# Will this change to a Trainium2 kernel pass its check?

The kernel runs 3 model parts in a row (olmo, olmoed, whisper) on the 8 cores of one Trainium2 chip. It is written with Tile and Bass and kept as a source tree under src/, which a build step joins into one file. The check builds it, runs it in the instruction-level simulator with the race detector on, and compares the outputs with a reference. The source before the change passes.

## The change

~~~diff
--- a/src/common/boxes.py
+++ b/src/common/boxes.py
@@ -1,11 +1,10 @@
 from src.common.types import BF, F32, P
 SHARED = {
-    "mixes0": (0, 256), "parts0": (0, 256), "wh_mixes1": (0, 192), "wh_out": (0, 160),
-    "mixes1": (1, 256), "parts1": (1, 256), "wh_rows1": (1, 160),
-    "ys0": (2, 256), "mixes": (2, 256), "wh_mixes2": (2, 192), "wh_hids2": (1, 96),
+    "mixes0": (0, 256), "parts0": (0, 256), "x2T": (0, 256), "wh_mixes1": (0, 192), "wh_out": (0, 160),
+    "mixes1": (1, 256), "parts1": (1, 256), "wh_rows1": (1, 160), "wh_hids2": (1, 96),
+    "ys0": (2, 256), "mixes": (2, 256), "wh_in": (2, 160), "wh_mixes2": (2, 192), "wh_hids1": (2, 192),
     "ys1": (3, 256), "x1s": (3, 256), "wh_rows2": (3, 160),
     "hT": (4, 256), "parts": (4, 256), "wh_hids0": (4, 192),
-    "x2T": (5, 256), "wh_in": (5, 160), "wh_hids1": (5, 192),
 }
 BOX = 2048
 STATS = {"qk_stats0": 2, "qk_stats1": 2, "qk_stats": 2, "y_sums0": 1, "y_sums1": 1, "y_sums": 1, "wh_stats1": 6, "wh_stats2": 6}
--- a/src/common/gated.py
+++ b/src/common/gated.py
@@ -11,10 +11,10 @@
     for w in (gate, up):
         acc.append(k.ps("mm", [P, 512]))
         yield from product(k, acc[-1][:], ((hT(kt), w(kt)) for kt in range(16)))
-    th, a, hid = k.sb("th", [P, 512]), k.sb("ga", [P, 512]), k.sb("hid_rows", [P, 512], BF)
+    th, hid = k.sb("th", [P, 512]), k.sb("hid_rows", [P, 512], BF)
     nc.scalar.activation(th[:], acc[0][:], ACT.Tanh, scale=0.5)
-    nc.vector.scalar_tensor_tensor(a[:], th[:], 1.0, acc[0][:], ALU.add, ALU.mult)
-    nc.vector.scalar_tensor_tensor(hid[:], a[:], half, acc[1][:], ALU.mult, ALU.mult)
+    nc.vector.scalar_tensor_tensor(th[:], th[:], 1.0, acc[0][:], ALU.add, ALU.mult)
+    nc.vector.scalar_tensor_tensor(hid[:], th[:], half, acc[1][:], ALU.mult, ALU.mult)
     return hid
 def flip_hidden(k, out, hid):
     tr = k.ps("tr", [P, 8, P], BF)
--- a/src/common/plan.py
+++ b/src/common/plan.py
@@ -31,14 +31,12 @@
 y_rows 256 olmo.join olmoed.join 2
 own_cols 512 olmo.mlp olmoed.experts
 th 2048 olmo.mlp olmoed.experts
-ga 2048 olmo.mlp olmoed.experts
 hid_rows 1024 olmo.mlp olmoed.experts 2
 box0 4096 all.first all.last
 box1 4096 all.first all.last
 box2 4096 all.first all.last
 box3 4096 all.first all.last
 box4 4096 all.first all.last
-box5 4096 all.first all.last
 qk_stats0 64 all.first all.last
 qk_stats1 64 all.first all.last
 qk_stats 64 all.first all.last
--- a/src/olmo/buffers.py
+++ b/src/olmo/buffers.py
@@ -37,11 +37,11 @@
 y_sum1 32 proj1 mlp
 scaled 1024 join mlp 2
 x1T0 4096 join join1
-x1T1 4096 mlp olmoed.join
+x1T1 4096 mlp olmoed.enter
 hid0 2048 mlp finish
-hid1 2048 mlp olmoed.join
+hid1 2048 mlp olmoed.enter
 part0 4096 mlp olmoed.enter
-part1 4096 olmoed.qkv olmoed.experts
+part1 4096 finish olmoed.experts
 x1_own0 512 mlp finish
 x1_own1 512 mlp olmoed.finish
 z_part 32 finish olmoed.finish 2
--- a/src/olmo/finish.py
+++ b/src/olmo/finish.py
@@ -1,13 +1,13 @@
 from src.common.norms import chunk_total, inverse_root
 from src.common.owners import summed
 from src.common.types import ALU, BF, P
-def finish(k, ch, x1, gain):
+def finish(k, ch, x1, gain, fill=0):
     nc = k.nc
     z = summed(k, k.exchange.receive(f"parts{ch.tb}"))
     k.marks[f"parts{ch.tb}"] = k.last_matmul
-    k.fill(1000)
+    k.fill(fill)
     total = chunk_total(k, "z", z)
-    k.fill(1000)
+    k.fill(fill)
     root = inverse_root(k, "z", total, 1, 2048, ch.cfg.eps)
     t, x2 = k.sb("z_scaled", [P, 256]), k.sb(f"x2_own{ch.tb}", [P, 256], BF)
     nc.vector.scalar_tensor_tensor(t[:], z, root[:], gain[:], ALU.mult, ALU.mult)
--- a/src/olmoed/enter.py
+++ b/src/olmoed/enter.py
@@ -4,7 +4,7 @@
 def send_input(k, cfg, x, gain):
     nc = k.nc
     total = chunk_total(k, "in", x[:])
-    k.fill(1000)
+    k.fill(1500)
     root = inverse_root(k, "in", total, 1, 2048, cfg.eps)
     h = k.sb("h_own", [P, 256], BF)
     nc.vector.scalar_tensor_tensor(h[:], x[:], root[:], gain[:], ALU.mult, ALU.mult)
--- a/src/olmoed/experts.py
+++ b/src/olmoed/experts.py
@@ -1,7 +1,7 @@
 from src.common.gated import flip_hidden, gated, partial_sums, send_piece
 from src.common.slots import cut
 from src.common.types import ALU, BF, P
-FILL = 180
+FILL = 120
 def block(k, which, e):
     w = [cut(k.stream.get(f"olmoed_{which}{e}{h}"), 8, 512) for h in range(2)]
     return lambda kt: w[kt // 8][:, kt % 8]
--- a/src/schedule.py
+++ b/src/schedule.py
@@ -83,13 +83,14 @@
     with k.stage("olmo", "mlp"):
         gated.run(m0.block(0))
         m1 = mlp.Mlp(k, c1, join.join(k, c1, xT[1]))
-        k.filler.add("mlp1", m1.rest(m1.block(0), m1.block(1), m1.down()))
+        k.filler.add("mlp1", m1.rest(m1.block(1), m1.down()))
         own = [own_rows(k, f"x1_own{m.ch.tb}", m.x1T) for m in (m0, m1)]
+        gated.run(m1.block(0))
         gated.run(m0.block(1))
         gated.run(m0.down())
     with k.stage("olmo", "finish"):
         k.fill(5000)
-        x2 = finish.finish(k, c0, own[0], gain)
+        x2 = finish.finish(k, c0, own[0], gain, fill=1500)
         k.stream.run(2, after=k.marks["parts0"])
         return x2, m1, lambda: second_block(k, c1, own[1], gain)
 def second_block(k, ch, own, gain):
@@ -103,7 +104,7 @@
         spread_rows(k, gain[:], small["g_a"][:])
         e_enter.send_input(k, OLMOED, x2, gain)
         tables = make_tables(k, OLMOED, small["gain"], small["turn"])
-        k.fill(5000)
+        k.filler.finish("mlp1")
         hT = e_enter.receive_input(k)
         h = lambda kt: hT[:, kt]
         k.stream.run(2, after=k.marks["hT"])
@@ -116,6 +117,7 @@
         e_enter.send_raw(k, x2)
         v = values(k, c, h, w["v"])
         qT, kT = flip_both(k, c, tq, tk)
+        add_memory()
         k.fill(3000)
     with k.stage("olmoed", "attend"):
         attend(k, c, [qT], [kT], [v], rows)
@@ -126,14 +128,13 @@
         e_join.send_residual(k, c, project_out(k, c, w["o"]))
         k.stream.forget("olmoed_o")
         k.stream.run(1, after=k.marks["mixes"])
-        k.filler.finish("mlp1")
+        k.fill(6000)
     with k.stage("olmoed", "join"):
         x1T, h2T = e_join.join(k, c, small["g_m"])
         k.stream.run(10, after=k.marks["y_sums"])
     with k.stage("olmoed", "experts"):
         m1.send_all()
         k.exchange.gather("y0_rows0", x2[:], ROWS, j=8, i=16)
-        add_memory()
         experts.experts(k, OLMOED, h2T, small["gates_bf"], {2: second})
         x1_own = own_rows(k, "x1_own", x1T)
     with k.stage("olmoed", "finish"):
@@ -176,8 +177,8 @@
 def plan_stream(k, small):
     olmo_plan.plan(k, OLMO, small["olmo"])
     olmoed_plan.plan_attention(k)
+    whisper_plan.plan_memory(k, WHISPER)
     olmoed_plan.plan_products(k, range(4))
-    whisper_plan.plan_memory(k, WHISPER)
     olmoed_plan.plan_sums(k, range(4))
     whisper_plan.plan_rest(k, WHISPER)
 def run(tc, ins, outs):
--- a/src/whisper/buffers.py
+++ b/src/whisper/buffers.py
@@ -5,9 +5,9 @@
 wh_up_bias 32 all.first all.last
 wh_first_gain 512 all.first enter
 wh_first_bias 512 all.first enter
-wh_keys 9216 olmoed.experts cross
-wh_values 4704 olmoed.experts cross
-wh_memT 7680 olmoed.experts selfout
+wh_keys 9216 olmoed.qkv cross
+wh_values 4704 olmoed.qkv cross
+wh_memT 7680 olmoed.qkv selfout
 wh_rows_gain 512 enter enter
 wh_rows_bias 512 enter enter
 valid 32 enter enter
~~~

## Review

Nothing has been printed yet besides the change, which moves the shared box tensors, buffer lifetimes, filler work and the weight stream order. What is the stage order in schedule.py, and where do mlp1, add_memory and the fills stand?

~~~text
$ cat -n src/schedule.py | sed -n '50,129p'
50	        h1 = lambda kt: xT[1][:, kt]
51	        stat = [k.sb(f"qk_stat{tb}", [P, 2]) for tb in range(2)]
52	        rows = k.sb("k_rows", [P, 2 * P])
53	        tq = qkv.turned(k, c0, 0, qkv.project(k, h0, w["q"]), stat[0], tables)
54	        tk = qkv.turned(k, c0, 1, qkv.project(k, h0, w["k"]), stat[0], tables)
55	        qkv.send_stat(k, c0, stat[0])
56	        xT.append(enter.flip_prompt(k, small["olmo"]["x"][1], 1))
57	        q1 = qkv.project(k, h1, w["q"])
58	        qT, kT = zip(flip_both(k, c0, tq, tk))
59	        k1 = qkv.project(k, h1, w["k"])
60	    with k.stage("olmo", "qkv1"):
61	        tq, tk = qkv.turned(k, c1, 0, q1, stat[1], tables), qkv.turned(k, c1, 1, k1, stat[1], tables)
62	        qkv.send_stat(k, c1, stat[1])
63	        v = [values(k, c0, h0, w["v"])]
64	    with k.stage("olmo", "attend"):
65	        attend(k, c0, qT, kT, v, rows)
66	        w["o"] = cut(k.stream.get("olmo_o"), 16, 256)
67	    with k.stage("olmo", "attend1"):
68	        q1T, k1T = flip_both(k, c1, tq, tk)
69	        v.append(values(k, c1, h1, w["v"]))
70	        attend(k, c1, [None, q1T], [kT[0], k1T], v, rows)
71	        k.stream.forget("olmo_q", "olmo_k", "olmo_v")
72	    with k.stage("olmo", "proj"):
73	        join.send_output(k, c0, project_out(k, c0, w["o"]), small["olmo"]["g_a2"])
74	        k.stream.run(2, after=k.marks["mixes0"])
75	    with k.stage("olmo", "proj1"):
76	        join.send_output(k, c1, project_out(k, c1, w["o"]), small["olmo"]["g_a2"])
77	        k.stream.forget("olmo_o")
78	    with k.stage("olmo", "join"):
79	        gain = k.sb("g_m2_rows", [P, 256], BF)
80	        spread_rows(k, gain[:], small["olmo"]["g_m2"][:])
81	        m0 = mlp.Mlp(k, c0, join.join(k, c0, xT[0]))
82	        k.stream.run(10, after=k.marks["y_sums0"])
83	    with k.stage("olmo", "mlp"):
84	        gated.run(m0.block(0))
85	        m1 = mlp.Mlp(k, c1, join.join(k, c1, xT[1]))
86	        k.filler.add("mlp1", m1.rest(m1.block(0), m1.block(1), m1.down()))
87	        own = [own_rows(k, f"x1_own{m.ch.tb}", m.x1T) for m in (m0, m1)]
88	        gated.run(m0.block(1))
89	        gated.run(m0.down())
90	    with k.stage("olmo", "finish"):
91	        k.fill(5000)
92	        x2 = finish.finish(k, c0, own[0], gain)
93	        k.stream.run(2, after=k.marks["parts0"])
94	        return x2, m1, lambda: second_block(k, c1, own[1], gain)
95	def second_block(k, ch, own, gain):
96	    with k.stage("olmo", "finish1"):
97	        x2 = finish.finish(k, ch, own, gain)
98	        k.exchange.gather("y0_rows1", x2[:], ROWS, j=8, i=16)
99	def olmoed(k, small, x2, m1, second, add_memory):
100	    c = Chain(OLMOED, 0)
101	    with k.stage("olmoed", "enter"):
102	        gain = k.sb("g_a_rows", [P, 256], BF)
103	        spread_rows(k, gain[:], small["g_a"][:])
104	        e_enter.send_input(k, OLMOED, x2, gain)
105	        tables = make_tables(k, OLMOED, small["gain"], small["turn"])
106	        k.fill(5000)
107	        hT = e_enter.receive_input(k)
108	        h = lambda kt: hT[:, kt]
109	        k.stream.run(2, after=k.marks["hT"])
110	    w = {n: cut(k.stream.get(f"olmoed_{n}"), 16, 256) for n in "qkvo"}
111	    with k.stage("olmoed", "qkv"):
112	        stat, rows = k.sb("qk_stat", [P, 2]), k.sb("k_rows", [P, P])
113	        tq = qkv.turned(k, c, 0, qkv.project(k, h, w["q"]), stat, tables)
114	        tk = qkv.turned(k, c, 1, qkv.project(k, h, w["k"]), stat, tables)
115	        qkv.send_stat(k, c, stat)
116	        e_enter.send_raw(k, x2)
117	        v = values(k, c, h, w["v"])
118	        qT, kT = flip_both(k, c, tq, tk)
119	        k.fill(3000)
120	    with k.stage("olmoed", "attend"):
121	        attend(k, c, [qT], [kT], [v], rows)
122	        k.stream.forget("olmoed_q", "olmoed_k", "olmoed_v")
123	        k.stream.run(3, after=k.marks["qk_stats"])
124	        k.fill(5000)
125	    with k.stage("olmoed", "proj"):
126	        e_join.send_residual(k, c, project_out(k, c, w["o"]))
127	        k.stream.forget("olmoed_o")
128	        k.stream.run(1, after=k.marks["mixes"])
129	        k.filler.finish("mlp1")
~~~

mlp1 filler is added at line 86 and finished at line 129 before the change. What follows, and how does run() build streams, and where is add_memory defined?

~~~text
$ cat -n src/schedule.py | sed -n '129,202p'
129	        k.filler.finish("mlp1")
130	    with k.stage("olmoed", "join"):
131	        x1T, h2T = e_join.join(k, c, small["g_m"])
132	        k.stream.run(10, after=k.marks["y_sums"])
133	    with k.stage("olmoed", "experts"):
134	        m1.send_all()
135	        k.exchange.gather("y0_rows0", x2[:], ROWS, j=8, i=16)
136	        add_memory()
137	        experts.experts(k, OLMOED, h2T, small["gates_bf"], {2: second})
138	        x1_own = own_rows(k, "x1_own", x1T)
139	    with k.stage("olmoed", "finish"):
140	        k.fill(4000)
141	        return e_finish.finish(k, x1_own)
142	def whisper(k, x3, memory, vec):
143	    nc, outs = k.nc, k.outs
144	    with k.stage("whisper", "enter"):
145	        w_enter.send_input(k, WHISPER, x3, vec)
146	        k.exchange.gather("y1_rows", x3[:], ROWS, j=8, i=16)
147	        k.fill(5000)
148	        hT = w_enter.receive_input(k)
149	        x = k.sb("wh_x", [96, 160], BF)
150	        y1 = k.exchange.receive("y1_rows")
151	        nc.sync.dma_start(out=x[:], in_=y1[0:96, bass.ds(k.sp_pid() * 160, 160)])
152	        nc.sync.dma_start(out=outs[1][:, :], in_=y1)
153	        for tb in range(2):
154	            nc.sync.dma_start(out=outs[0][tb * P : (tb + 1) * P, :], in_=k.exchange.receive(f"y0_rows{tb}"))
155	    qk, vo, cqo = (k.stream.get(f"wh_{n}") for n in ("qk", "vo", "cqo"))
156	    with k.stage("whisper", "selfattn"):
157	        self_attention(k, WHISPER, hT, whisper_plan.head_cols(qk, 0), whisper_plan.head_cols(qk, 1), whisper_plan.head_cols(vo, 0), vec)
158	        k.fill(4000)
159	    with k.stage("whisper", "selfout"):
160	        y = heads.project_out(k, "wh_mixes1", whisper_plan.out_cols(vo), vec.row("b_o"))
161	        x1 = residual.send_residual(k, 1, y, x)
162	        k.fill(4000)
163	        hT = residual.receive_norm(k, WHISPER, 1, vec.norm("g_c"), vec.norm("b_c"))
164	        k.filler.finish("memory")
165	    with k.stage("whisper", "cross"):
166	        cross_attention(k, WHISPER, hT, whisper_plan.head_cols(cqo, 0), memory, vec)
167	    with k.stage("whisper", "crossout"):
168	        y = heads.project_out(k, "wh_mixes2", whisper_plan.out_cols(cqo), vec.row("b_co"))
169	        x2 = residual.send_residual(k, 2, y, x1)
170	        hT = residual.receive_norm(k, WHISPER, 2, vec.norm("g_m"), vec.norm("b_m"))
171	    with k.stage("whisper", "mlp"):
172	        w_mlp.send_hidden(k, hT, vec)
173	    with k.stage("whisper", "down"):
174	        w_mlp.send_last(k, x2, vec)
175	        nc.sync.dma_start(out=outs[2][:, :], in_=k.exchange.receive("wh_out").rearrange("t r c -> t (r c)"))
176	def plan_stream(k, small):
177	    olmo_plan.plan(k, OLMO, small["olmo"])
178	    olmoed_plan.plan_attention(k)
179	    olmoed_plan.plan_products(k, range(4))
180	    whisper_plan.plan_memory(k, WHISPER)
181	    olmoed_plan.plan_sums(k, range(4))
182	    whisper_plan.plan_rest(k, WHISPER)
183	def run(tc, ins, outs):
184	    with ExitStack() as stack:
185	        k = Kernel(tc, ins, outs, PLANS, stack)
186	        small = {}
187	        with k.stage("olmo", "enter"):
188	            small["olmo"] = {"gain": k.sb("rope_gain", [1, 512], BF), "turn": k.sb("rope_turn", [P, 2, 2, 64], BF)}
189	            small["olmo"].update(g_a2=k.sb("g_a2", [P, 2], BF), g_m2=k.sb("g_m2", [8, 256], BF))
190	            small["olmo"]["x"] = [k.sb(f"x_nat{tb}", [P, 2048], BF) for tb in range(2)]
191	        with k.stage("olmoed", "enter"):
192	            small["olmoed"] = {"gain": k.sb("rope_gain", [1, 512], BF), "turn": k.sb("rope_turn", [P, 2, 1, 64], BF)}
193	            small["olmoed"].update(g_a=k.sb("g_a", [8, 256], BF), g_m=k.sb("g_m", [P, 16], BF), gates_bf=k.sb("gates_bf", [P, 4], BF))
194	        with k.stage("whisper", "enter"):
195	            vec, memory = Vectors(k), Memory(k, WHISPER)
196	        with tc.manual_schedule(engines=ORDERED):
197	            plan_stream(k, small)
198	            k.dve_pid()
199	            k.make_consts()
200	            x2, m1, second = olmo(k, small, vec)
201	            x3 = olmoed(k, small["olmoed"], x2, m1, second, lambda: k.filler.add("memory", memory.steps(k, WHISPER, vec)))
202	            whisper(k, x3, memory, vec)
~~~

The change puts x2T in the box of parts0. What does olmoed/enter.py issue for hT, x2T and their reads?

~~~text
$ cat -n src/olmoed/enter.py | sed -n '1,24p'
1	from src.common.norms import chunk_total, inverse_root
2	from src.common.owners import flipped
3	from src.common.types import ALU, BF, P
4	def send_input(k, cfg, x, gain):
5	    nc = k.nc
6	    total = chunk_total(k, "in", x[:])
7	    k.fill(1000)
8	    root = inverse_root(k, "in", total, 1, 2048, cfg.eps)
9	    h = k.sb("h_own", [P, 256], BF)
10	    nc.vector.scalar_tensor_tensor(h[:], x[:], root[:], gain[:], ALU.mult, ALU.mult)
11	    k.fill(1500)
12	    send_flipped(k, "hT", h)
13	def send_flipped(k, name, rows):
14	    own = flipped(k, f"{name}_own", rows[:])
15	    k.exchange.gather(name, own[:].rearrange("p k i -> p (k i)"), "R p c -> S p R c")
16	def send_raw(k, x):
17	    send_flipped(k, "x2T", x)
18	def receive_input(k):
19	    every = k.exchange.receive("hT").rearrange("p r (k i) -> p k r i", i=16)
20	    hT = k.sb("h_flat", [P, 16, P], BF)
21	    for half, copy in enumerate((k.nc.vector.tensor_copy, k.nc.scalar.copy)):
22	        at = slice(8 * half, 8 * half + 8)
23	        k.marks["hT"] = copy(hT[:, at].rearrange("p k (r i) -> p k r i", i=16), every[:, at])
24	    return hT
~~~

schedule.py line 185 builds the Kernel. How does kernel.py route sb, ps, fill, stage and marks?

~~~text
$ cat -n src/common/kernel.py | sed -n '1,40p'
1	from contextlib import ExitStack, contextmanager
2	from src.common.arena import Arena
3	from src.common.banks import Banks
4	from src.common.consts import Consts
5	from src.common.exchange import Exchange
6	from src.common.filler import Filler
7	from src.common.stream import Stream
8	from src.common.types import F32
9	class Kernel:
10	    def __init__(self, tc, ins, outs, plans, stack: ExitStack):
11	        self.tc, self.nc, self.ins, self.outs = tc, tc.nc, ins, outs
12	        self.layer, self.pids = "all", {}
13	        self.arena, self.bank_plan = Arena(tc, stack, plans), Banks(tc, stack)
14	        self.stream = Stream(self, stack)
15	        self.exchange = Exchange(self, stack)
16	        self.filler, self.marks = Filler(), {}
17	    def make_consts(self):
18	        self.consts = Consts(self)
19	    def sp_pid(self):
20	        if "sp" not in self.pids:
21	            self.pids["sp"] = self.nc.sync.partition_id()
22	        return self.pids["sp"]
23	    def dve_pid(self):
24	        if "dve" not in self.pids:
25	            self.pids["dve"] = self.nc.vector.partition_id()
26	        return self.pids["dve"]
27	    @contextmanager
28	    def stage(self, layer, name):
29	        before, self.layer = self.layer, layer
30	        with self.nc.named_scope(f"{layer}.{name}"):
31	            yield
32	        self.layer = before
33	    def sb(self, tag, shape, dtype=F32):
34	        return self.arena.tile(self.layer, tag, list(shape), dtype)
35	    def ps(self, tag, shape, dtype=F32):
36	        return self.bank_plan.tile(tag, shape, dtype)
37	    def dram(self, name, shape, dtype):
38	        return self.nc.dram_tensor(name, list(shape), dtype)
39	    def fill(self, ns):
40	        self.filler.fill(ns)
~~~

kernel.py line 7 imports Stream. How does stream.py queue, get, run and forget weight tiles, and how does the plan order matter?

~~~text
$ cat -n src/common/stream.py | sed -n '1,45p'
1	from src.common.order import wait_for
2	from src.common.types import BF, P
3	SLOTS = 16
4	SLOT = 4096
5	RUN = 2048
6	class Stream:
7	    def __init__(self, k, stack):
8	        self.k = k
9	        self.pool = stack.enter_context(k.tc.sbuf_pool(name="ring", bufs=SLOTS))
10	        self.landed = [k.tc.alloc_semaphore(f"landed{i}") for i in range(SLOTS)]
11	        self.items, self.slots, self.next, self.turn, self.gate = [], {}, 0, 0, None
12	    def add(self, name, parts):
13	        self.items.append((name, parts))
14	    def small(self, load):
15	        self.items.append((None, load))
16	    def run(self, slots, after=None):
17	        self.gate = after or self.gate
18	        while self.next < len(self.items) and (slots or self.items[self.next][0] is None):
19	            name, what = self.items[self.next]
20	            self.next += 1
21	            if name is None:
22	                what()
23	            else:
24	                self._load(name, what)
25	                slots -= 1
26	    def _load(self, name, parts):
27	        parts = parts() if callable(parts) else parts
28	        slot, sem = self.pool.tile([P, SLOT], BF, tag="slot", name=f"w_{name}"), self.landed[self.turn % SLOTS]
29	        self.turn += 1
30	        with self.k.tc.tile_critical(name=f"load_{name}", done={(sem, 16 * len(parts)): [slot]}) as section:
31	            for view, src in parts:
32	                self.k.nc.sync.dma_start(out=view(slot), in_=src, max_dma_last_dim=RUN).then_inc(sem, 16)
33	        if self.gate is not None:
34	            wait_for(self.k.tc, section, self.gate, "keeps the DMA engines free for an exchange")
35	            self.gate = None
36	        self.slots[name] = slot
37	    def get(self, name):
38	        return self.slots[name]
39	    def forget(self, *names):
40	        for name in names:
41	            del self.slots[name]
42	    def done(self, *names):
43	        for name in names:
44	            del self.slots[name]
45	            self.run(1)
~~~

stream.py loads a ring of 16 slots in plan order. Hazards: x2T over parts0, wh_in and wh_hids1 in new boxes, memory weights not loaded or blocking the ring, PSUM held by fillers. Where do fills, loads and releases stand?

~~~text
$ grep -rnE 'k\.fill\(|stream\.(get|run|forget|done|small)|exchange\.receive|FILL' src
src/olmoed/experts.py:4:FILL = 180
src/olmoed/experts.py:6:    w = [cut(k.stream.get(f"olmoed_{which}{e}{h}"), 8, 512) for h in range(2)]
src/olmoed/experts.py:20:        k.stream.done(*(f"olmoed_{w}{e}{h}" for w in ("gate", "up") for h in range(2)))
src/olmoed/experts.py:23:    down = [cut(k.stream.get(f"olmoed_down{i // 2}{i % 2}"), 2, 2048) for i in range(8)]
src/olmoed/experts.py:26:        k.fill(FILL)
src/olmoed/experts.py:27:    k.stream.done(*(f"olmoed_down{e}{h}" for e in range(cfg.experts) for h in range(2)))
src/olmoed/enter.py:7:    k.fill(1000)
src/olmoed/enter.py:11:    k.fill(1500)
src/olmoed/enter.py:19:    every = k.exchange.receive("hT").rearrange("p r (k i) -> p k r i", i=16)
src/olmoed/finish.py:4:    z = summed(k, k.exchange.receive("parts"))
src/olmoed/join.py:7:    own = k.exchange.receive("x2T").rearrange("p r (k i) -> p k r i", i=16)[:, bass.ds(k.dve_pid() * 2, 2)]
src/olmoed/join.py:15:    sums = k.exchange.receive("y_sums")
src/olmoed/join.py:19:    x1T = k.exchange.receive("x1s").rearrange("p r (b t) -> p (r b) t", b=2)
src/whisper/selfattn.py:26:    k.fill(1000)
src/whisper/mlp.py:7:    w = [cut(k.stream.get("wh_up0"), 6, 640), cut(k.stream.get("wh_up1"), 4, 640)]
src/whisper/mlp.py:22:    k.stream.done("wh_up0", "wh_up1")
src/whisper/mlp.py:25:    every = [k.exchange.receive(f"wh_hids{i}").rearrange("p r (n t) -> p r n t", t=96) for i in range(3)]
src/whisper/mlp.py:26:    w = [cut(k.stream.get(f"wh_down{i}"), 20, 160) for i in range(2)]
src/whisper/mlp.py:33:    k.stream.done("wh_down0", "wh_down1")
src/whisper/enter.py:17:    k.fill(1000)
src/whisper/enter.py:22:    k.fill(1000)
src/whisper/enter.py:26:    every = k.exchange.receive("wh_in").rearrange("p r (k i) -> p k r i", i=16)
src/whisper/memory.py:13:            mem = cut(k.stream.get(f"wh_mem{ch}"), 3, 1280)
src/whisper/memory.py:14:            w = [head_cols(k.stream.get("wh_ckv"), i) for i in range(2)]
src/whisper/memory.py:21:            k.stream.done(f"wh_mem{ch}")
src/whisper/memory.py:38:        k.stream.done("wh_ckv")
src/whisper/heads.py:19:    mixes = k.exchange.receive(name).rearrange("p r (x t) -> p r x t", x=2)
src/whisper/residual.py:13:    stats = k.exchange.receive(f"wh_stats{i}")
src/whisper/residual.py:18:    rows = k.exchange.receive(f"wh_rows{i}")
src/schedule.py:42:    k.stream.run(8)
src/schedule.py:45:    w = {n: cut(k.stream.get(f"olmo_{n}"), 16, 256) for n in "qkv"}
src/schedule.py:66:        w["o"] = cut(k.stream.get("olmo_o"), 16, 256)
src/schedule.py:71:        k.stream.forget("olmo_q", "olmo_k", "olmo_v")
src/schedule.py:74:        k.stream.run(2, after=k.marks["mixes0"])
src/schedule.py:77:        k.stream.forget("olmo_o")
src/schedule.py:82:        k.stream.run(10, after=k.marks["y_sums0"])
src/schedule.py:91:        k.fill(5000)
src/schedule.py:93:        k.stream.run(2, after=k.marks["parts0"])
src/schedule.py:106:        k.fill(5000)
src/schedule.py:109:        k.stream.run(2, after=k.marks["hT"])
(67 lines in all)
~~~

stream.py lines 16 to 25 issue loads in plan order. What weights do the memory steps get, when do they release them, and under which stage do they allocate?

~~~text
$ cat -n src/whisper/memory.py | sed -n '1,46p'
1	from src.common.slots import cut
2	from src.common.types import ALU, BF, P
3	from src.whisper.heads import PLACES
4	from src.whisper.plan import head_cols
5	class Memory:
6	    def __init__(self, k, cfg):
7	        self.keys, self.values = k.sb("wh_keys", [65, 3, cfg.frames], BF), k.sb("wh_values", [P, 12, 3, 65], BF)
8	    def steps(self, k, cfg, vec):
9	        nc = k.nc
10	        nc.gpsimd.memset(self.values[:, :, :, 64:65], 1.0)
11	        nc.gpsimd.memset(self.keys[64:65], 1.0)
12	        for ch in range(4):
13	            mem = cut(k.stream.get(f"wh_mem{ch}"), 3, 1280)
14	            w = [head_cols(k.stream.get("wh_ckv"), i) for i in range(2)]
15	            with k.stage("whisper", "memory"):
16	                memT = k.sb("wh_memT", [P, 10, 3, P], BF)
17	            for pair in range(5):
18	                with k.stage("whisper", "memory"):
19	                    self.flip(k, memT, mem, pair)
20	                yield 500
21	            k.stream.done(f"wh_mem{ch}")
22	            flat = memT[:].rearrange("p k f c -> p k (f c)")
23	            at = slice(cfg.chunk * ch, cfg.chunk * (ch + 1))
24	            for part, cols, rows in ((0, slice(0, 128), 128), (1, slice(128, 192), 64)):
25	                acc = k.ps("mm", [P, 512])[0:rows, 0 : cfg.chunk]
26	                for kt in range(10):
27	                    nc.tensor.matmul(acc, w[0][:, kt, cols], flat[:, kt], start=kt == 0, stop=kt == 9)
28	                    yield 200
29	                for h, (own, p) in enumerate(PLACES):
30	                    if p == part:
31	                        nc.vector.tensor_scalar(self.keys[0:64, h, at], acc[own], vec.column("b_ck", part)[own], None, ALU.add)
32	            for f in range(3):
33	                acc = k.ps("mm", [P, 512])[:, 0:192]
34	                for kt in range(10):
35	                    nc.tensor.matmul(acc, memT[:, kt, f], w[1][:, kt], start=kt == 0, stop=kt == 9)
36	                    yield 110
37	                nc.scalar.copy(self.values[:, 3 * ch + f, :, 0:64], acc.rearrange("p (h c) -> p h c", h=3))
38	        k.stream.done("wh_ckv")
39	    def flip(self, k, memT, mem, pair):
40	        tr = k.ps("tr", [P, 8, P], BF)
41	        for i in range(6):
42	            kt, f = 2 * pair + i // 3, i % 3
43	            cols = mem[:, f].rearrange("p (r c b) -> p r b c", c=P, b=2)[:, kt // 2, kt % 2]
44	            k.nc.tensor.transpose(tr[:, i], cols, k.consts.ident_bf[:])
45	        copy = k.nc.vector.tensor_copy if pair % 2 else k.nc.scalar.copy
46	        copy(memT[:, 2 * pair : 2 * pair + 2].rearrange("p k f c -> p (k f) c"), tr[:, 0:6])
~~~

memory.py line 38 releases wh_ckv last. How do the experts read their weights, release slots, run fills and call the function for chain 1?

~~~text
$ cat -n src/olmoed/experts.py | sed -n '1,33p'
1	from src.common.gated import flip_hidden, gated, partial_sums, send_piece
2	from src.common.slots import cut
3	from src.common.types import ALU, BF, P
4	FILL = 180
5	def block(k, which, e):
6	    w = [cut(k.stream.get(f"olmoed_{which}{e}{h}"), 8, 512) for h in range(2)]
7	    return lambda kt: w[kt // 8][:, kt % 8]
8	def experts(k, cfg, h2T, gates_bf, between):
9	    nc = k.nc
10	    gates, hid = k.sb("gates", [P, 4]), k.sb("hid", [P, 16, P], BF)
11	    nc.vector.tensor_scalar(gates[:], gates_bf[:], 0.5, None, ALU.mult)
12	    before = None
13	    for e in range(cfg.experts):
14	        steps = gated(k, lambda kt: h2T[:, kt], block(k, "gate", e), block(k, "up", e), gates[:, e : e + 1])
15	        for i in range(16):
16	            next(steps)
17	        if before is not None:
18	            flip_hidden(k, hid[:, 4 * e - 4 : 4 * e], before)
19	        before = finish_steps(steps)
20	        k.stream.done(*(f"olmoed_{w}{e}{h}" for w in ("gate", "up") for h in range(2)))
21	        between.get(e, lambda: None)()
22	    flip_hidden(k, hid[:, 12:16], before)
23	    down = [cut(k.stream.get(f"olmoed_down{i // 2}{i % 2}"), 2, 2048) for i in range(8)]
24	    part = k.sb("part", [P, 2048], BF)
25	    for _ in partial_sums(k, part, hid, lambda kt: down[kt // 2][:, kt % 2], 16, lambda part, cols: send_piece(k, "parts", part, cols)):
26	        k.fill(FILL)
27	    k.stream.done(*(f"olmoed_down{e}{h}" for e in range(cfg.experts) for h in range(2)))
28	def finish_steps(steps):
29	    while True:
30	        try:
31	            next(steps)
32	        except StopIteration as end:
33	            return end.value
~~~

stream.py lines 16 to 25 issue loads in plan order. How many ring items and small loads does whisper/plan.py queue in plan_memory and plan_rest?

~~~text
$ cat -n src/whisper/plan.py | sed -n '1,31p'
1	import concourse.bass as bass
2	from src.common.slots import cut, paired, rows
3	from src.common.types import P
4	from src.whisper.config import CFG, first_column
5	HALF = CFG.kt * 192
6	def head_cols(slot, i):
7	    return slot[:, HALF * i : HALF * i + HALF].rearrange("p (k c) -> p k c", k=CFG.kt)
8	def out_cols(slot):
9	    return slot[:, HALF : HALF + 1920].rearrange("p (j x c) -> p j x c", j=4, x=3)
10	def head_loads(k, i, name):
11	    at = first_column(k.sp_pid())
12	    src = paired(k.ins[f"whisper_{name}"][:, bass.ds(at, 192)])
13	    return [((lambda s, b=b: head_cols(s, i).rearrange("p (r b) c -> p r b c", b=2)[:, :, b]), src[:, :, b]) for b in range(2)]
14	def out_loads(k, name):
15	    src = k.ins[f"whisper_{name}"][:, :].rearrange("(j x) c -> x j c", x=320)
16	    return [((lambda s, x=x, n=n: out_cols(s)[0:n, :, x]), src[128 * x : 128 * x + n]) for x, n in enumerate((128, 128, 64))]
17	def plan_memory(k, cfg):
18	    k.stream.add("wh_ckv", lambda: head_loads(k, 0, "w_ck") + head_loads(k, 1, "w_cv"))
19	    for i in range(4):
20	        frames = k.ins["whisper_mem"][cfg.chunk * i : cfg.chunk * (i + 1), :].rearrange("(f p) c -> p f c", p=P)
21	        k.stream.add(f"wh_mem{i}", [((lambda s, f=f: cut(s, 3, 1280)[:, f]), frames[:, f]) for f in range(3)])
22	def plan_rest(k, cfg):
23	    add = k.stream.add
24	    add("wh_qk", lambda: head_loads(k, 0, "w_q") + head_loads(k, 1, "w_k"))
25	    add("wh_vo", lambda: head_loads(k, 0, "w_v") + out_loads(k, "w_o"))
26	    add("wh_cqo", lambda: head_loads(k, 0, "w_cq") + out_loads(k, "w_co"))
27	    up, down = k.ins["whisper_w_up"][:, :], k.ins["whisper_w_down"][:, :].rearrange("(k p) c -> p k c", p=P)
28	    for i, (first, n) in enumerate(((0, 3), (3, 2))):
29	        add(f"wh_up{i}", rows(up, first, n, 640))
30	    for i in range(2):
31	        add(f"wh_down{i}", [(lambda s: cut(s, 20, 160), down[:, 20 * i : 20 * i + 20])])
~~~

How many ring items do plan_attention, plan_products and plan_sums queue for olmoed?

~~~text
$ cat -n src/olmoed/plan.py | sed -n '1,22p'
1	from src.common.rope import load_tables
2	from src.common.slots import by_head, rows, shard, tall
3	from src.common.types import P
4	def load_vectors(k, cfg, small):
5	    ins, queue = k.ins, k.nc.sync
6	    load_tables(k, cfg, small["gain"], small["turn"], queue)
7	    queue.dma_start(out=small["g_a"][:], in_=ins["olmoed_g_a"][:].rearrange("(j c) -> j c", j=8))
8	    queue.dma_start(out=small["g_m"][:].rearrange("p (r b) -> p r b", b=2), in_=ins["olmoed_g_m"][:].rearrange("(r p b) -> p r b", p=P, b=2))
9	    queue.dma_start(out=small["gates_bf"][:], in_=ins["olmoed_gates"][:, :])
10	def plan_attention(k):
11	    for n in ("q", "k", "v"):
12	        k.stream.add(f"olmoed_{n}", shard(k.ins[f"olmoed_w_{n}"][:, :]))
13	    k.stream.add("olmoed_o", by_head(k.ins["olmoed_w_o"][:, :]))
14	def plan_products(k, experts):
15	    for e in experts:
16	        for w in ("gate", "up"):
17	            for h in range(2):
18	                k.stream.add(f"olmoed_{w}{e}{h}", rows(k.ins[f"olmoed_w_{w}"][e], 4 * h, 4, 512))
19	def plan_sums(k, experts):
20	    for e in experts:
21	        for h in range(2):
22	            k.stream.add(f"olmoed_down{e}{h}", tall(k.ins["olmoed_w_down"][e], 2 * h, 2))
~~~

How many ring items does the olmo plan queue, and how many loads does it start itself?

~~~text
$ cat -n src/olmo/plan.py | sed -n '1,22p'
1	from src.common.rope import load_tables
2	from src.common.slots import by_head, columns, shard, tall
3	from src.common.types import P
4	def plan(k, cfg, small):
5	    nc, ins, add = k.nc, k.ins, k.stream.add
6	    def prompt(tb, queue):
7	        queue.dma_start(out=small["x"][tb][:], in_=ins["olmo_x"][tb * P : (tb + 1) * P, :])
8	    prompt(0, nc.scalar)
9	    load_tables(k, cfg, small["gain"], small["turn"], nc.scalar)
10	    nc.scalar.dma_start(out=small["g_a2"][:], in_=ins["olmo_g_a2"][:].rearrange("(p b) -> p b", b=2))
11	    nc.scalar.dma_start(out=small["g_m2"][:], in_=ins["olmo_g_m2"][:].rearrange("(j c) -> j c", j=8))
12	    add("olmo_q", shard(ins["olmo_w_q"][:, :]))
13	    add("olmo_k", shard(ins["olmo_w_k"][:, :]))
14	    k.stream.small(lambda: prompt(1, nc.sync))
15	    add("olmo_v", shard(ins["olmo_w_v"][:, :]))
16	    add("olmo_o", by_head(ins["olmo_w_o"][:, :]))
17	    for i in range(2):
18	        for w in ("gate", "up"):
19	            for h in range(2):
20	                add(f"olmo_{w}{i}{h}", columns(ins[f"olmo_w_{w}"][:, 512 * i : 512 * i + 512], 4 * h, 4))
21	    for i in range(4):
22	        add(f"olmo_down{i}", tall(ins["olmo_w_down"][:, :], 2 * i, 2))
~~~

Counting the items that the plans add puts wh_ckv at ring item 21 and olmoed_up21 at item 37, sixteen later, while memory.py line 38 releases wh_ckv last. Fills of 3000, 5000 and 6000 reach the memory steps before the experts. Summing the yields, the memory steps pause after the tenth matmul of chunk 1 holding an mm bank unread when the experts begin. How many mm banks does banks.py give?

~~~text
$ cat -n src/common/banks.py | sed -n '1,24p'
1	from src.common.types import F32
2	PLAN = {
3	    "mm": (0, 1, 5),
4	    "tr": (5, 1, 2),
5	    "small": (7, 1, 1),
6	}
7	BANK = 2048
8	class Banks:
9	    def __init__(self, tc, stack):
10	        self.pool = stack.enter_context(tc.psum_pool(name="banks", bufs=1))
11	        self.count = 0
12	    def tile(self, tag, shape, dtype):
13	        first, banks, copies = PLAN[tag]
14	        self.count += 1
15	        n = banks * BANK // (4 if dtype == F32 else 2)
16	        whole = self.pool.tile([128, n], dtype, tag=tag, offset=first * BANK, bufs=copies, name=f"{tag}_{self.count}")
17	        size = 1
18	        for x in shape[1:]:
19	            size *= x
20	        flat = whole[0 : shape[0], 0:size]
21	        if len(shape) == 2:
22	            return flat
23	        names = "abcd"[: len(shape) - 1]
24	        return flat.rearrange(f"p ({' '.join(names)}) -> p {' '.join(names)}", **dict(zip(names[:-1], shape[1:-1])))
~~~

banks.py line 3 gives mm five hand-placed copies, and the held memory bank leaves four for gated, which holds two accumulators. stream.py line 28 takes each slot from a pool with 16 buffers under one tag; nothing read gives the slot choice of a tag, so that stays open. Does the changed kernel pass?

## Verdict

1. The change moves x2T, wh_in and wh_hids1 into other boxes, drops box5 and ga, finishes mlp1 in olmoed.enter and starts the memory steps in olmoed.qkv, with their weights queued before the products.
2. x2T now overwrites parts0. schedule.py 104 to 118 sends hT after parts0 was summed, and projects hT before send_raw; this likely orders the overwrite. The new neighbours of wh_in and wh_hids1 are likely phases apart; whisper/mlp.py was not read.
3. Weights are present when asked for: items 21 to 24 (wh_ckv, wh_mem0 to wh_mem2) come from lines 93 and 109; done in memory.py 21 brings wh_mem3. Items 26 to 40 precede the experts, and done adds one for each slot it releases.
4. The weightiest risk is wh_ckv, held until memory.py 38, and an mm accumulator held across the experts. The 14000 of fill before them does not cover 39200. Strict rotation would block item 37 on wh_ckv and deadlock. With any free slot, 22 earlier releases admit item 38, and four free mm banks serve gated. The slot choice was not shown and stays open; free slots are likely.
5. Rewriting th in place is elementwise. Space was not summed.

Forecast: passes.

## The check

~~~text
tile_stack_olmo_olmoed_whisper.py: 50 modules, 1514 lines
Relative error of output 0 in the simulator: 5.200e-03
Relative error of output 1 in the simulator: 6.083e-03
Relative error of output 2 in the simulator: 7.088e-03
1 passed
~~~

## What the pass rests on

The changed kernel passed, so x2T in box 0 is safe although every core writes it remotely. A box whose reader comes after the hT broadcast would lack that order. In common/qkv.py, does a core wait for anything from the others between receiving hT and send_raw?

~~~text
$ cat -n src/common/qkv.py | sed -n '1,29p'
1	from src.common.norms import inverse_root, token_rows
2	from src.common.pe import accumulate
3	from src.common.rope import turn_half
4	from src.common.types import ACT, ALU, AX, BF, P
5	KT = 16
6	SCALE = 0.088388348
7	def project(k, hT, w):
8	    acc = k.ps("mm", [P, 512])
9	    accumulate(k.nc, acc[:, 0:256], ((hT(kt), w[:, kt]) for kt in range(KT)))
10	    return acc[:, 0:256]
11	def turned(k, ch, which, acc, stat, tables):
12	    nc = k.nc
13	    junk, out = k.sb("junk", [P, 256], BF), k.sb(f"turned{which}{ch.sfx}", [P, 256], BF)
14	    nc.scalar.activation(junk[:], acc, ACT.Square, accum_out=stat[:, which : which + 1])
15	    part = slice(2 * which, 2 * which + 2)
16	    turn_half(k, out[:], acc, tables[0][:, ch.tb, part], tables[1][:, ch.tb, part])
17	    return out
18	def send_stat(k, ch, stat):
19	    k.exchange.gather(f"qk_stats{ch.sfx}", stat[:], "R p c -> S p R c")
20	def factors(k, ch, rows):
21	    nc = k.nc
22	    stats = k.exchange.receive(f"qk_stats{ch.sfx}")
23	    total, scale = k.sb("qk_total", [P, 2]), k.sb(f"qk_scale{ch.sfx}", [P, 2])
24	    k.marks[f"qk_stats{ch.sfx}"] = nc.vector.tensor_reduce(total[:], stats.rearrange("p r c -> p c r"), axis=AX, op=ALU.add)
25	    root = inverse_root(k, "qk", total[:], 2, 2048, ch.cfg.eps)
26	    token_rows(k, rows, root[:, 1:2])
27	    nc.vector.tensor_scalar(scale[:, 0:1], root[:, 0:1], SCALE, None, ALU.mult)
28	    nc.vector.tensor_scalar(scale[:, 1:2], root[:, 0:1], -SCALE, None, ALU.mult)
29	    return scale
~~~

The changed kernel passed, and boxes.py as changed puts x2T in box 0 with parts0. What do src/common/owners.py lines 1 to 29 show on the engines that sum parts0 and flip x2 before its send?

~~~text
$ cat -n src/common/owners.py | sed -n '1,29p'
1	import concourse.bass as bass
2	from src.common.pe import accumulate
3	from src.common.types import BF, P
4	def summed(k, parts):
5	    z = k.ps("mm", [P, 512])[:, 0:256]
6	    pick = k.consts.pick[:].rearrange("p j x i -> p j (x i)")
7	    k.last_matmul = accumulate(k.nc, z, ((pick[:, j], parts[:, 256 * j : 256 * j + 256]) for j in range(8)))
8	    return z
9	def own_rows(k, tag, xT):
10	    nc = k.nc
11	    mine, rows = k.sb("own_cols", [P, 2, 8, 16], BF), k.sb(tag, [P, 256], BF)
12	    own = xT[:, :, bass.ds(k.dve_pid() * 16, 16)]
13	    nc.vector.tensor_copy(mine[:], own.rearrange("p (j b) i -> p b j i", b=2))
14	    tr = k.ps("tr", [P, 8, P], BF)
15	    for b in range(2):
16	        nc.tensor.transpose(tr[:, b], mine[:, b].rearrange("p j i -> p (j i)"), k.consts.ident_bf[:])
17	    nc.scalar.copy(rows[:].rearrange("p (c b) -> p b c", b=2), tr[:, 0:2])
18	    return rows
19	def flipped(k, tag, rows):
20	    nc = k.nc
21	    tr, out = k.ps("tr", [P, 8, P], BF), k.sb(tag, [P, 16, 16], BF)
22	    for b in range(2):
23	        nc.tensor.transpose(tr[:, b], rows.rearrange("p (c b) -> p b c", b=2)[:, b], k.consts.ident_bf[:])
24	    nc.vector.tensor_copy(out[:].rearrange("p (j b) i -> p b j i", b=2), tr[:, 0:2].rearrange("p b (j i) -> p b j i", i=16))
25	    return out
26	def spread_rows(k, out, chunks):
27	    n, acc = chunks.shape[0], k.ps("small", [P, 256])
28	    k.nc.tensor.matmul(acc[:], k.consts.spread[0:n], chunks, start=True, stop=True)
29	    k.nc.scalar.copy(out, acc[:])
~~~

The changed kernel passed, and olmoed/enter.py line 15 sends through exchange.gather. Where does lib/concourse/tile.py describe the collective's shared outs, its handshake and what a send waits for on other cores?

~~~text
$ grep -rnE 'shared_outs|handshake|def remote_dma_broadcast_einops' lib/concourse/tile.py
(library or docs, not printed)
~~~

qkv.py lines 7 to 19 show no receive before send_raw, and owners.py line 7 sums parts0 by matmul. The grep pointed to lib/concourse/tile.py line 952. Do its lines say whether a send waits for the readers on other cores?

~~~text
$ cat -n lib/concourse/tile.py | sed -n '950,1015p'
(library or docs, not printed)
~~~

qkv.py lines 7 to 19 show no receive before send_raw, and owners.py line 7 sums parts0 by matmul. In lib/concourse/tile.py from line 690, what is asked of a kernel that reuses a shared out?

~~~text
$ cat -n lib/concourse/tile.py | sed -n '686,760p'
(library or docs, not printed)
~~~

The kernel lines printed so far show no receive between receive_input and send_raw. So the choice of box may carry the safety. Does x2T in box 4, whose hT the receivers may still be copying, break the run?

The change puts x2T over parts0, which each core sums before it sends hT; a core that has received hT from all eight can overwrite box 0. The projections in schedule.py lines 113 and 114 precede send_raw and read hT. With x2T in box 4, over hT itself, a sender knows that the other cores sent hT, but not that they copied it out in olmoed/enter.py line 23. That copy and the remote write of x2T on the same bytes should have no order, so the race detector should report them.

~~~diff
--- a/src/common/boxes.py
+++ b/src/common/boxes.py
@@ -1,6 +1,6 @@
 from src.common.types import BF, F32, P
 SHARED = {
-    "mixes0": (0, 256), "parts0": (0, 256), "x2T": (0, 256), "wh_mixes1": (0, 192), "wh_out": (0, 160),
+    "mixes0": (0, 256), "parts0": (0, 256), "x2T": (4, 256), "wh_mixes1": (0, 192), "wh_out": (0, 160),
     "mixes1": (1, 256), "parts1": (1, 256), "wh_rows1": (1, 160), "wh_hids2": (1, 96),
     "ys0": (2, 256), "mixes": (2, 256), "wh_in": (2, 160), "wh_mixes2": (2, 192), "wh_hids1": (2, 192),
     "ys1": (3, 256), "x1s": (3, 256), "wh_rows2": (3, 160),
~~~

The build succeeds and the run ends in a data race: RaceCondition on box4 between another core's remote write of x2T and the vector or scalar copy that reads hT in olmoed/enter.py line 23.

~~~text
tile_stack_olmo_olmoed_whisper.py: 50 modules, 1514 lines
E   concourse.bass_interp.WorkerRaceCondition: Worker process crashed during simulation: 1 (exit code 1), 2 (exit code 1), 3 (exit code 1), 4 (exit code 1), 5 (exit code 1), 6 (exit code 1), 7 (exit code 1), 8 (exit code 1)
E   Worker 1 raised bass_rust.RaceCondition: Multi-core race on all_box4_5_107: prior op issued by core 0, current op issued by core 7 (detected on core 0)
E   WRITE(all_box4_5_107) without proper synchronization with prior op READ(all_box4_5_107) which is core 0 DVE instruction #115, but this WRITE is only synchronized with core 0 DVE instructions through #109.
E   Prior Instruction I-1184 : DVE TensorCopy wait:S[DMAHW4_88]>=32 out=[dt.bfloat16@olmoed_h_flat_171_1183_set:[[2048, 128], [1, 1024]]] in=[dt.bfloat16@all_box4_5_107_set:[[2048, 128], [16, 8], [256, 8], [1, 16]]]  update:S[DVE_88]++1 layer=timed_kernel/olmoed.enter
E   Current Instruction I-1261 :  PL RemoteDMABroadcastHostgenTriggerAnt wait:S[DVE_88]>=124 out=[dt.bfloat16@all_box4_5_107_set:[[2048, 128], [1, 2048]]] in=[dt.bfloat16@olmoed_x2T_own_182_1257_set:[[256, 128], [1, 256]]] contiguous_bytes=512 remote_sem=119 remote_sem_name=collective_2_88 local_sem_update=SyncUpdate(sync_type='semaphore', id=163, ant_name='DMAHOSTGEN3_88', update_mode='sem-add-imm', update_value=16, update_reg=None) src_stride_d=0 src_stride_i=262144 src_stride_j=0 dst_stride_s=512 dst_stride_i=262144 dst_stride_j=0 dim_i=128 dim_j=1 dst_shared=False cce=0 cce_dtype=0 replica_group_size=8 port_peer_only=False  layer=timed_kernel/olmoed.qkv
E   Prior READ AP: PhysicalAccessPattern(ap=[[2048, 128], [16, 8], [256, 8], [1, 16]], offset=0, dtype=dt.bfloat16, dynamic_ap_info=None, memref='all_box4_5_107', memsetref='all_box4_5_107_set', shape_register=None, bass_ap=None)
E   Current WRITE AP: PhysicalAccessPattern(ap=[[2048, 128], [1, 256]], offset=1792, dtype=dt.bfloat16, dynamic_ap_info=None, memref='all_box4_5_107', memsetref='all_box4_5_107_set', shape_register=None, bass_ap=None)
E   Shadow view of prior READ:818
E   Shadow view of current WRITE:816
E   Prior Instruction Traceback:
E     File "test_sim_stack_olmo_olmoed_whisper.py", line 1161, in test_tile_stack_olmo_olmoed_whisper
E       _rtest()
E     File "test_sim_stack_olmo_olmoed_whisper.py", line 867, in test_tile_stack_olmo_olmoed_whisper
E       _ret = tile_stack_olmo_olmoed_whisper_kernel(tc, ins, outs)
E     File "src/main.py:6, in tile_stack_olmo_olmoed_whisper_kernel
E       schedule__run(tc, ins, outs)
E     File "src/schedule.py:202, in schedule__run
E       x3 = schedule__olmoed(k, small["olmoed"], x2, m1, second, lambda: k.filler.add("memory", memory.steps(k, whisper_config__CFG, vec)))
E     File "src/schedule.py:108, in schedule__olmoed
E       hT = olmoed_enter__receive_input(k)
E     File "src/olmoed/enter.py:23, in olmoed_enter__receive_input
E       k.marks["hT"] = copy(hT[:, at].rearrange("p k (r i) -> p k r i", i=16), every[:, at])
E   Current Instruction Traceback:
E     File "test_sim_stack_olmo_olmoed_whisper.py", line 1161, in test_tile_stack_olmo_olmoed_whisper
E       _rtest()
E     File "test_sim_stack_olmo_olmoed_whisper.py", line 867, in test_tile_stack_olmo_olmoed_whisper
E       _ret = tile_stack_olmo_olmoed_whisper_kernel(tc, ins, outs)
E     File "src/main.py:6, in tile_stack_olmo_olmoed_whisper_kernel
E       schedule__run(tc, ins, outs)
E     File "src/schedule.py:202, in schedule__run
E       x3 = schedule__olmoed(k, small["olmoed"], x2, m1, second, lambda: k.filler.add("memory", memory.steps(k, whisper_config__CFG, vec)))
E     File "src/schedule.py:117, in schedule__olmoed
E       olmoed_enter__send_raw(k, x2)
E     File "src/olmoed/enter.py:17, in olmoed_enter__send_raw
E       olmoed_enter__send_flipped(k, "x2T", x)
E     File "src/olmoed/enter.py:15, in olmoed_enter__send_flipped
E       k.exchange.gather(name, own[:].rearrange("p k i -> p (k i)"), "R p c -> S p R c")
E     File "src/common/exchange.py:13, in gather
E       self.send(name, src, at, repeat=pattern, sizes=sizes or None)
E     File "src/common/exchange.py:11, in send
...
E       trigger = self.tc.nc.gpsimd.remote_dma_broadcast_einops(
E     File "concourse/bass.py", line 830, in remote_dma_broadcast_einops
E   (The other workers' errors are in this exception's `raised`, and on stderr.)
1 failed
~~~

## Why

The changed boxes.py puts x2T into box 0, over parts0. In owners.py line 7 a matmul sums parts0; finish.py and olmoed/enter.py derive hT from that sum. Each core's hT broadcast therefore follows its reading of parts0, and schedule.py receives and projects hT before send_raw sends x2T. The changed kernel passed. With x2T alone moved to box 4, over hT itself, the run raised RaceCondition: core 7's x2T write was not ordered after core 0's DVE copy of hT at olmoed/enter.py line 23. No run isolates the hT order with x2T in box 0, nor why the pass survives wh_ckv held in the ring and an mm bank held across the experts. In these versions x2T held in a box apart from hT, and raced in hT's box with a copy made after the hT exchange.

Read before the verdict: src/schedule.py:50-129, src/schedule.py:129-202, src/olmoed/enter.py:1-24, src/common/kernel.py:1-40, src/common/stream.py:1-45, src/whisper/memory.py:1-46, src/olmoed/experts.py:1-33, src/whisper/plan.py:1-31, src/olmoed/plan.py:1-22, src/olmo/plan.py:1-22, src/common/banks.py:1-24.
